# Will this change to a Trainium2 kernel pass its check?

The kernel runs 3 model parts in a row (pe, gru, lumina) on the 8 cores of one Trainium2 chip. It is written with Tile and Bass and kept as a source tree under src/, which a build step joins into one file. The check builds it, runs it in the instruction-level simulator with the race detector on, and compares the outputs with a reference. The source before the change passes.

## The change

~~~diff
--- a/src/common/lanes.py
+++ b/src/common/lanes.py
@@ -1,12 +1,13 @@
 from contextlib import contextmanager
-ENGINES = ("tensor", "vector", "scalar", "gpsimd")
+ENGINES = ("tensor", "vector", "scalar", "gpsimd", "sync")
 class Lanes:
     def __init__(self, kit, name):
         self.kit, self.name = kit, name
-        self.sems = {e: kit.tc.alloc_semaphore(f"{name}_{e}") for e in ENGINES}
+        self.sems = {e: kit.tc.alloc_semaphore(f"{name}_{e}") for e in ENGINES[:4]}
         self.count = dict.fromkeys(ENGINES, 0)
         self.seen = {(a, b): 0 for a in ENGINES for b in ENGINES}
         self.last, self.unmarked = {}, {e: set() for e in ENGINES}
+        self.extra = []
     @contextmanager
     def section(self):
         done = {}
@@ -15,6 +16,8 @@
             for tensor, marks in self.last.items():
                 for engine, n in marks.items():
                     done.setdefault((self.sems[engine], n), []).append(self.kit.arena.placed[tensor][:])
+            for key, tile in self.extra:
+                done.setdefault(key, []).append(tile[:])
             assert not any(self.unmarked.values()), f"unmarked at the end: {self.unmarked}"
     def _waits(self, engine, after):
         need = {}
@@ -52,6 +55,10 @@
     def pool(self, method, *args, after=(), mark=True, **kwargs):
         after = [*after, ("gpsimd", self.count["gpsimd"])]
         return self._emit("gpsimd", method, after, mark, (), args, kwargs)
+    def sp(self, method, *args, after=(), **kwargs):
+        for other, n in self._waits("sync", after):
+            self.kit.nc.sync.wait_ge(self.sems[other], n)
+        return getattr(self.kit.nc.sync, method)(*args, **kwargs)
     def group(self, out, pairs, after=(), **kwargs):
         pairs = list(pairs)
         for i, (lhsT, rhs) in enumerate(pairs):
--- a/src/common/stream.py
+++ b/src/common/stream.py
@@ -16,6 +16,15 @@
         with self.kit.tc.tile_critical(name=f"load{self.n}", done={(sem, 16): [tile[:]] for sem in sems}):
             for sem, (out, src) in zip(sems, pieces):
                 queue.dma_start(out=out, in_=src).then_inc(sem, 16)
+    def load_in(self, L, items, after):
+        n = 0
+        for tile, parts in items:
+            for part in parts:
+                for out, src in _pieces(*part):
+                    sem = self.ring[n]
+                    n += 1
+                    L.sp("dma_start", out=out, in_=src, after=after).then_inc(sem, 16)
+                    L.extra.append(((sem, 16), tile))
 def _pieces(out, src):
     if len(out.shape) < 3:
         return [(out, src)]
--- a/src/lumina/front.py
+++ b/src/lumina/front.py
@@ -3,7 +3,7 @@
 from src.common.warm import warm
 from src.gru import outputs as gru_outputs
 from src.gru.config import SEQ
-from src.lumina import attention, heads
+from src.lumina import attention, heads, load, modulate
 from src.lumina.config import DH, HEADS, KD, KX, OWN, SPLIT, T, TT
 class Front:
     def __init__(self, kit):
@@ -26,10 +26,13 @@
     kit.exchange.gather(lu.nall[:], kit.gru.n[:].rearrange("p k t -> p (k t)"), "R p c -> S p R c", hold=True)
 def run(kit):
     f = Front(kit)
+    gains, late = modulate.gains(f.L), load.late_weights(kit)
     with f.L.section():
         tail = gru_outputs.other_steps(f.L, kit, [f.psum[:, 3], f.psum[:, 4]])
         warm(f.L, f.psum[:, 5], kit.lumina.wqkv[:, 0, 0:512], 6)
+        gains()
         heads.shape_input(f)
+        kit.stream.load_in(f.L, late, [f.ready[0]])
         heads.project(f)
         heads.rotate_and_root(f)
         heads.norm_and_turn(f)
--- a/src/lumina/modulate.py
+++ b/src/lumina/modulate.py
@@ -1,33 +1,44 @@
-from src.common.matmul import accumulate
 from src.common.names import ACTF, ALU, BF, F32, P
 from src.lumina.config import KD, MOD_TILES, MODS
-def silu_of_condition(kit):
-    nc, lu, arena = kit.nc, kit.lumina, kit.arena
-    lu.cols.turn(nc, arena.bank("lu_modbank", [P, 1024], BF), kit.const.ident)
-    cond = lu.cols.cols_of("cond")
-    work = arena.tile("lu_silu", [P, 3, KD], F32)
-    a, b, s = (work[:, i, :] for i in range(3))
-    nc.vector.tensor_scalar_min(a, cond, 0.0)
-    nc.vector.tensor_scalar_max(b, cond, 0.0)
-    nc.scalar.activation(out=a, in_=a, func=ACTF.Exp)
-    nc.scalar.activation(out=b, in_=b, func=ACTF.Exp, scale=-1.0)
-    nc.vector.tensor_tensor(out=b, in0=a, in1=b, op=ALU.add)
-    nc.vector.reciprocal(b, b)
-    nc.vector.tensor_tensor(out=s, in0=a, in1=b, op=ALU.mult)
-    lu.silu = arena.tile("lu_silub", [P, KD], BF)
-    nc.vector.tensor_tensor(out=lu.silu[:], in0=s, in1=cond, op=ALU.mult)
-def modulate(kit):
-    nc, lu, arena = kit.nc, kit.lumina, kit.arena
-    bank = arena.bank("lu_modbank", [P, MOD_TILES], F32)
-    for m in range(MOD_TILES):
-        accumulate(kit, bank[:, m : m + 1], ((lu.wmod[:, k, P * m : P * m + P], lu.silu[:, k : k + 1]) for k in range(KD)))
-    own = arena.tile("lu_modown", [P, MOD_TILES], F32)
-    nc.vector.tensor_tensor(out=own[:], in0=bank[:], in1=lu.cols.cols_of("b_mod"), op=ALU.add)
-    lu.mods = arena.tile("lu_mods", [P, 8, MOD_TILES], F32)
-    kit.exchange.gather(lu.mods[:], own[:], "R p m -> S p R m")
-    lu.more = arena.tile("lu_more", [P, 2, KD], F32)
-    for i, m in enumerate((1, 4)):
-        nc.vector.tensor_scalar_add(lu.more[:, i, :], mod(kit, m), 1.0)
+class Modulation:
+    def __init__(self, kit, L):
+        arena = kit.arena
+        self.kit, self.L, self.m = kit, L, 0
+        self.work = arena.tile("lu_silu", [P, 3, KD], F32)
+        self.silu = arena.tile("lu_silub", [P, KD], BF)
+        self.own = arena.tile("lu_modown", [P, MOD_TILES], F32)
+    def silu_of_condition(self, bank, after):
+        L, cols = self.L, self.kit.lumina.cols
+        turned = L.turn(bank[:, : cols.n], cols.rows[:], after=after, mark=True)
+        read = L.dve("tensor_copy", out=cols.cols[:], in_=bank[:, : cols.n], after=[turned])
+        cond = cols.cols_of("cond")
+        a, b, s = (self.work[:, i, :] for i in range(3))
+        low = L.dve("tensor_scalar_min", a, cond, 0.0, after=[read])
+        high = L.dve("tensor_scalar_max", b, cond, 0.0)
+        low = L.act("activation", out=a, in_=a, func=ACTF.Exp, after=[low])
+        high = L.act("activation", out=b, in_=b, func=ACTF.Exp, scale=-1.0, after=[high])
+        mark = L.dve("tensor_tensor", out=b, in0=a, in1=b, op=ALU.add, after=[low, high])
+        mark = L.dve("reciprocal", b, b, after=[mark])
+        mark = L.dve("tensor_tensor", out=s, in0=a, in1=b, op=ALU.mult, after=[mark])
+        self.ready = L.dve("tensor_tensor", out=self.silu[:], in0=s, in1=cond, op=ALU.mult, after=[mark])
+        return read
+    def piece(self, bank, n, after):
+        w = self.kit.lumina.wmod
+        for m in range(self.m, self.m + n):
+            pairs = [(w[:, k, P * m : P * m + P], self.silu[:, k : k + 1]) for k in range(KD)]
+            self.mark = self.L.group(bank[:, m : m + 1], pairs, after=[self.ready, *after])
+        self.m += n
+    def finish(self, bank):
+        assert self.m == MOD_TILES
+        return self.L.dve("tensor_tensor", out=self.own[:], in0=bank, in1=self.kit.lumina.cols.cols_of("b_mod"), op=ALU.add, after=[self.mark])
+    def gather(self):
+        lu = self.kit.lumina
+        lu.mods = self.kit.arena.tile("lu_mods", [P, 8, MOD_TILES], F32)
+        self.kit.exchange.gather(lu.mods[:], self.own[:], "R p m -> S p R m")
+def gains(L):
+    lu = L.kit.lumina
+    lu.more = L.kit.arena.tile("lu_more", [P, 2, KD], F32)
+    return lambda: [L.dve("tensor_scalar_add", lu.more[:, i, :], mod(L.kit, m), 1.0) for i, m in enumerate((1, 4))]
 def mod(kit, m):
     assert 0 <= m < MODS
     return kit.lumina.mods[:].rearrange("p r i -> p (r i)")[:, KD * m : KD * m + KD]
--- a/src/lumina/plan.py
+++ b/src/lumina/plan.py
@@ -2,7 +2,7 @@
 from src.common.lay import lay, lay_banks
 from src.lumina.config import D, DH, FF, HEADS, KD, KF, KX, MOD_TILES, OWN, QKV, T
 BUFS = [
-    *lay(54 * KB, ("lu_wmod", KD * MOD_TILES * 128 * 2, "setup", "lu_mod")),
+    *lay(54 * KB, ("lu_wmod", KD * MOD_TILES * 128 * 2, "setup", "pe_attn")),
     *lay(
         86 * KB,
         ("lu_wqkv", KD * QKV * 2, "gru_drive", "lu_qkv"),
@@ -19,7 +19,7 @@
         ("lu_yT", KD * OWN * 2, "lu_out", "lu_out"),
         ("lu_mix", 8 * 2 * OWN * 2, "lu_qkv", "lu_swap"),
     ),
-    *lay(22 * KB, ("lu_wgu", KD * 2 * FF * 2, "gru_steps", "lu_ffn")),
+    *lay(22 * KB, ("lu_wgu", KD * 2 * FF * 2, "lu_enter", "lu_ffn")),
     *lay(
         196 * KB,
         ("lu_nall", 8 * KX * OWN * 2, "gru_drive", "lu_qkv"),
@@ -63,7 +63,6 @@
     *lay(189 * KB + 512, ("lu_sums", KD * OWN * 4, "lu_out", "lu_out")),
 ]
 BANKS = [
-    *lay_banks(2, ("lu_modbank", 1, "lu_mod", "lu_mod")),
     *lay_banks(0, ("lu_front", 8, "lu_qkv", "lu_attn")),
     *lay_banks(0, ("lu_back", 4, "lu_oproj", "lu_spread")),
     *lay_banks(0, ("lu_mlp", 5, "lu_ffn", "lu_ffn"), ("lu_mlp2", 3, "lu_ffn", "lu_ffn")),
--- a/src/memory.py
+++ b/src/memory.py
@@ -3,7 +3,7 @@
 from src.lumina import plan as lumina_plan
 from src.pe import plan as pe_plan
 STAGES = (
-    "setup pe_norm pe_qkv pe_attn lu_mod pe_swap pe_oproj pe_up pe_down pe_out gru_drive gru_steps gru_out "
+    "setup pe_norm pe_qkv pe_attn pe_swap pe_oproj pe_up pe_down pe_out gru_drive gru_steps gru_out "
     "lu_enter lu_qkv lu_attn lu_swap lu_oproj lu_spread lu_ffn lu_reduce lu_out"
 ).split()
 CONSTANTS = lay(
@@ -22,13 +22,13 @@
     ("pe_low", 2 * 8, "pe_norm", "pe_attn"),
     ("pe_inv", 2 * 16, "pe_norm", "pe_attn"),
     ("pe_bias", 3 * 4, "pe_norm", "pe_attn"),
-    ("lu_rows", 256, "setup", "lu_mod"),
-    ("lu_cols", 21 * 4, "setup", "lu_mod"),
-    ("lu_silu", 3 * 12 * 4, "setup", "lu_mod"),
-    ("lu_silub", 12 * 2, "setup", "lu_mod"),
-    ("lu_modown", 9 * 4, "lu_mod", "pe_swap"),
+    ("lu_rows", 256, "setup", "pe_attn"),
+    ("lu_cols", 21 * 4, "setup", "pe_attn"),
+    ("lu_silu", 3 * 12 * 4, "setup", "pe_attn"),
+    ("lu_silub", 12 * 2, "setup", "pe_attn"),
+    ("lu_modown", 9 * 4, "setup", "pe_swap"),
     ("lu_mods", 72 * 4, "setup", "lu_out"),
-    ("lu_more", 24 * 4, "lu_mod", "lu_out"),
+    ("lu_more", 24 * 4, "lu_enter", "lu_out"),
     ("lu_root", 2 * 24, "lu_qkv", "lu_qkv"),
     ("lu_trig", 2 * 2 * 32 * 2, "setup", "gru_steps"),
     ("lu_gains", 2 * 64 * 2, "setup", "gru_steps"),
--- a/src/pe/ffn.py
+++ b/src/pe/ffn.py
@@ -1,18 +1,31 @@
 from src.common.names import ACTF, ALU, P
 from src.pe.config import FF, KD, KF
+FIRST = 6
 def up(b):
     L, pe = b.L, b.kit.pe
     b.gelu = []
     part = FF // 4
     scaled = L.dve("tensor_tensor", out=pe.bias_down[:], in0=pe.cols.cols_of("b_down"), in1=pe.cols.cols_of("ls_m"), op=ALU.mult)
-    for m in range(KF):
+    slots = [b.banks.take() for _ in range(FIRST)]
+    for k in range(KD):
+        for m, (slot, bank, free) in enumerate(slots):
+            w, at = pe.wup[P * m // part], P * m % part
+            flags = dict(start=k == 0, stop=k == KD - 1, after=[b.h2_ready[k], *free], mark=k == KD - 1)
+            mark = L.pe("matmul", bank, lhsT=w[:, k, at : at + P], rhs=b.h2[:, k, :], **flags)
+            if k == KD - 1:
+                _gelu(b, m, slot, bank, mark)
+    for m in range(FIRST, KF):
         w, at = pe.wup[P * m // part], P * m % part
         slot, bank, free = b.banks.take()
-        mark = L.group(bank, ((w[:, k, at : at + P], b.h2[:, k, :]) for k in range(KD)), after=[*b.h2_ready, *free])
-        b.gelu.append(L.act("activation", out=b.hid[:, m], in_=bank, func=ACTF.Gelu_apprx_tanh, bias=pe.cols.col("b_up", m), after=[mark]))
-        b.banks.give(slot, b.gelu[-1])
-        if m < KD:
-            b.shifted = L.dve("tensor_scalar", out=pe.x1[:, m], in0=pe.x1[:, m], scalar1=pe.bias_down[:, m : m + 1], scalar2=None, op0=ALU.add, after=[scaled])
+        mark = L.group(bank, ((w[:, k, at : at + P], b.h2[:, k, :]) for k in range(KD)), after=free)
+        _gelu(b, m, slot, bank, mark)
+        if m - FIRST < KD:
+            x1 = pe.x1[:, m - FIRST]
+            b.shifted = L.dve("tensor_scalar", out=x1, in0=x1, scalar1=pe.bias_down[:, m - FIRST : m - FIRST + 1], scalar2=None, op0=ALU.add, after=[scaled])
+def _gelu(b, m, slot, bank, mark):
+    bias = b.kit.pe.cols.col("b_up", m)
+    b.gelu.append(b.L.act("activation", out=b.hid[:, m], in_=bank, func=ACTF.Gelu_apprx_tanh, bias=bias, after=[mark]))
+    b.banks.give(slot, b.gelu[-1])
 def down(b):
     L, pe = b.L, b.kit.pe
     part = KF // 8
--- a/src/pe/finish.py
+++ b/src/pe/finish.py
@@ -17,14 +17,13 @@
         self.free = [self.L.dve("tensor_copy", out=out, in_=self.bank[:HALF, :512], after=[mark])]
 def send(kit):
     pe = kit.pe
-    out = kit.outs[0][:, :].rearrange("(t s j) f -> s t j f", s=8, j=SPAN)
-    for t in range(TILES):
-        half, at = divmod(t * SPAN, HALF)
-        kit.nc.sync.dma_start(out=out[0, t], in_=pe.ytok[at : at + SPAN, half])
     pe.sent = ToRank0(kit, "pe", [2, HALF, D], "a p f -> p a f")
     pe.sent.send(pe.ytok[:])
 def store(kit):
     out = kit.outs[0][:, :].rearrange("(t s j) f -> s t j f", s=8, j=SPAN)
+    for t in range(TILES):
+        half, at = divmod(t * SPAN, HALF)
+        kit.nc.gpsimd.dma_start(out=out[0, t], in_=kit.pe.ytok[at : at + SPAN, half])
     def write(queue, parts):
         rows = parts.rearrange("s a (t j) f -> s (a t) j f", j=SPAN)
         for t in range(TILES):
--- a/src/pe/front.py
+++ b/src/pe/front.py
@@ -1,10 +1,12 @@
 from src.common.lanes import Lanes, Ring
 from src.common.names import BF, F32, P
+from src.lumina.modulate import Modulation
 from src.pe import attention, norm, qkv
 from src.pe.config import CHUNKS, D, HEADS, KD, SPAN, T, TILES
 UNITS = attention.UNITS
 EARLY = 1
 AHEAD = ((4, 3, 3, 3, 3), (3, 3, 3, 2, 2), (3, 3, 3, 2, 2), (2, 2, 1, 1, 1), (1, 1, 1, 1, 1), (0,) * 5)
+MOD_UNITS = (1, 2, 3)
 class Front:
     def __init__(self, kit):
         arena, pe = kit.arena, kit.pe
@@ -29,6 +31,8 @@
         self.smax = Ring([self.psum[:, 6], self.psum[:, 7]])
         self.free = {bank: [] for bank in range(8)}
         self.stats, self.evac = {}, {}
+        self.mod = Modulation(kit, self.L)
+        self.modbank = self.psum[:, 4, 300:309]
         self.projected, self.ready = {}, {}
         self.reduced, self.joined, self.row, self.exp, self.mixed, self.divided = {}, {}, {}, {}, {}, {}
     def bf16(self, bank):
@@ -45,11 +49,13 @@
         qkv.fold_norm(f)
         qkv.fill_rows(f)
         qkv.trig_tables(f)
+        f.free[4] = [f.mod.silu_of_condition(f.bf16(4), f.free[4])]
         todo = _maxima(f)
         _project(f, 0, turn=(2, 3, 4, 5), stats=(4, 5))
         _project(f, 1, turn=(6, 7, 8, 9), stats=(6, 7, 8, 9))
         _project(f, 2, todo=todo)
         _attend(f, todo)
+    return f.mod
 def _project(f, c, turn=(), todo=None, stats=()):
     turn = list(turn)
     for t in stats[::2]:
@@ -103,10 +109,14 @@
                 next(todo)
             if pair == 1 and u > 1 and u % HEADS:
                 attention.store(f, u - 2)
+            if u in MOD_UNITS and pair == 0:
+                f.mod.piece(f.modbank, 3, f.free[4])
             if u and pair >= 1:
                 attention.mix(f, u - 1, pair - 1)
         if u:
             attention.divide(f, u - 1)
+        if u == MOD_UNITS[-1]:
+            f.free[4] = [f.mod.finish(f.modbank)]
     for i in range(attention.unit(last)[4]):
         attention.mix(f, last, i)
     attention.divide(f, last)
--- a/src/pe/outproj.py
+++ b/src/pe/outproj.py
@@ -26,17 +26,11 @@
 def second_norm(b):
     L, pe = b.L, b.kit.pe
     centered, root = b.norm.center(2)
+    rstd = b.norm.rstd(1)
     b.h2_ready = []
-    half = KD // 2
-    gained = [L.dve("tensor_scalar_mul", b.c[:, k], b.c[:, k], pe.cols.col("g_m", k), after=[*centered, b.norm.squared]) for k in range(KD)]
-    for i in range(2):
-        here = slice(half * i, half * i + half)
-        mark = L.dve("tensor_tensor", out=b.c[:, here], in0=b.c[:, here], in1=b.norm.rstd(half), op=ALU.mult, after=[root, *gained])
-        for k in range(half * i, half * i + half):
-            bias = pe.cols.col("b_m", k)
-            if k % 4:
-                done = L.act("activation", out=b.h2[:, k], in_=b.c[:, k], func=ACTF.Identity, bias=bias, after=[mark])
-            else:
-                done = L.dve("tensor_scalar_add", b.h2[:, k], b.c[:, k], bias, after=[mark])
-            b.h2_ready.append(done)
+    for k in range(KD):
+        gain, bias = pe.cols.col("g_m", k), pe.cols.col("b_m", k)
+        c = b.c[:, k]
+        mark = L.dve("scalar_tensor_tensor", out=c, in0=c, scalar=gain, in1=rstd[:, 0], op0=ALU.mult, op1=ALU.mult, after=[root, *centered, b.norm.squared])
+        b.h2_ready.append(L.act("activation", out=b.h2[:, k], in_=c, func=ACTF.Identity, bias=bias, after=[mark]))
 
--- a/src/schedule.py
+++ b/src/schedule.py
@@ -7,7 +7,6 @@
 from src.lumina import front as lu_front
 from src.lumina import load as lu_load
 from src.lumina import mlp as lu_mlp
-from src.lumina import modulate as lu_modulate
 from src.lumina import rope as lu_rope
 from src.pe import back as pe_back
 from src.pe import finish as pe_finish
@@ -29,15 +28,15 @@
     lu_load.small_loads(kit)
     kit.stream.load(lu_load.mod_weights(kit))
     kit.stream.load(pe_load.early_weights(kit))
-    pe_front.run(kit)
+    mod = pe_front.run(kit)
     kit.stream.load(pe_load.own_rows(kit, pid))
     kit.stream.load(pe_load.late_weights(kit))
     pe_outproj.swap(kit)
     pe_norm.own_residual(kit)
     gru_load.small_loads(kit)
     gru_drive.first_state(kit)
-    lu_modulate.silu_of_condition(kit)
-    lu_modulate.modulate(kit)
+    mod.gather()
+    kit.tc.no_sync_barrier()
     lu_load.trig_loads(kit)
     lu_rope.tables(kit)
     kit.stream.load(pe_load.up_weights(kit, "pe_wup2", 2))
@@ -47,7 +46,6 @@
     kit.stream.load(lu_load.early_weights(kit), depth=4)
     gru_run.run(kit)
     pe_finish.send(kit)
-    kit.stream.load(lu_load.late_weights(kit), depth=4)
 def lumina_layer(kit):
     lu_front.gather(kit)
     kit.tc.no_sync_barrier()
~~~

## Review

The diff moves modulation into the section of src/pe/front.py, on bank 4 columns 300:309 of the front's psum. Nothing has been read yet. Question from that hunk: which calls write and read bank 4 before and during the attention units, and how does the free dictionary order them?

~~~text
$ cat -n src/pe/front.py | sed -n '1,80p'
1	from src.common.lanes import Lanes, Ring
2	from src.common.names import BF, F32, P
3	from src.pe import attention, norm, qkv
4	from src.pe.config import CHUNKS, D, HEADS, KD, SPAN, T, TILES
5	UNITS = attention.UNITS
6	EARLY = 1
7	AHEAD = ((4, 3, 3, 3, 3), (3, 3, 3, 2, 2), (3, 3, 3, 2, 2), (2, 2, 1, 1, 1), (1, 1, 1, 1, 1), (0,) * 5)
8	class Front:
9	    def __init__(self, kit):
10	        arena, pe = kit.arena, kit.pe
11	        self.kit, self.L = kit, Lanes(kit, "front")
12	        self.psum = arena.bank("pe_front", [P, 8, 512], F32)
13	        self.work = arena.tile("pe_stats", [P, TILES, 16], F32)
14	        nrm = arena.tile("pe_nrm", [P, 4, D], BF)
15	        self.nrm = Ring([nrm[:, i] for i in range(4)])
16	        self.hT = arena.tile("pe_hT", [P, KD, T], BF)
17	        self.raw = arena.tile("pe_raw", [P, 2, T], BF)
18	        turned = arena.tile("pe_turned", [P, 2, 2, 512], BF)
19	        self.turned = Ring([turned[:, i] for i in range(2)])
20	        self.bias = arena.tile("pe_bias", [P, 3], F32)
21	        self.cos, self.sin = arena.tile("pe_cos", [P, T], BF), arena.tile("pe_sin", [P, T], BF)
22	        self.pT = arena.tile("pe_pT", [P, 2, TILES, 512], BF)
23	        self.mixn = arena.tile("pe_mixn", [P, 2, 4, P], BF)
24	        self.small = arena.tile("pe_small", [P, 2, 4, 4], F32)
25	        self.low = arena.tile("pe_low", [P, 2, 4], BF)
26	        self.inverse = arena.tile("pe_inv", [P, 2, 4], F32)
27	        pe.mixT = arena.tile("pe_mixT", [P, 8, TILES, SPAN], BF)
28	        self.turn = Ring([self.bf16(0), self.bf16(1)])
29	        self.smax = Ring([self.psum[:, 6], self.psum[:, 7]])
30	        self.free = {bank: [] for bank in range(8)}
31	        self.stats, self.evac = {}, {}
32	        self.projected, self.ready = {}, {}
33	        self.reduced, self.joined, self.row, self.exp, self.mixed, self.divided = {}, {}, {}, {}, {}, {}
34	    def bf16(self, bank):
35	        return self.psum[:, bank].bitcast(BF)
36	def run(kit):
37	    f = Front(kit)
38	    qkv.head_tiles(f)
39	    with f.L.section():
40	        f.L.act("preload_act_table_set", "natural_log_exp_and_others", mark=False)
41	        norm.rows(f, (0, 1))
42	        norm.turn(f, 0)
43	        norm.turn(f, 1)
44	        norm.rows(f, (2, 3))
45	        qkv.fold_norm(f)
46	        qkv.fill_rows(f)
47	        qkv.trig_tables(f)
48	        todo = _maxima(f)
49	        _project(f, 0, turn=(2, 3, 4, 5), stats=(4, 5))
50	        _project(f, 1, turn=(6, 7, 8, 9), stats=(6, 7, 8, 9))
51	        _project(f, 2, todo=todo)
52	        _attend(f, todo)
53	def _project(f, c, turn=(), todo=None, stats=()):
54	    turn = list(turn)
55	    for t in stats[::2]:
56	        norm.rows(f, (t, t + 1))
57	    def between(n=2):
58	        if turn:
59	            norm.turn(f, turn.pop(0))
60	        for _ in range(n if todo else 0):
61	            next(todo)
62	    at, n = CHUNKS[c]
63	    for i in range(2):
64	        qkv.project(f, i, c)
65	        if (i, c) == (0, 0):
66	            qkv.join_bias(f)
67	        qkv.store_raw(f, i, c)
68	        between()
69	    for i in range(2):
70	        qkv.rotate(f, i, c)
71	        for t in range(n // P // 2):
72	            qkv.values(f, c, n // P // 2 * i + t)
73	            between(1 if n == 512 else 2)
74	    qkv.store_values(f, c)
75	    while turn:
76	        norm.turn(f, turn.pop(0))
77	def _maxima(f):
78	    for u in range(EARLY):
79	        for j in range(2):
80	            for i in range(4):
~~~

Those lines show free[bank] starts empty and the new silu is to run between trig_tables and _project. Question: how do the functions in qkv called here use banks 4 and others, and which free marks do they set and wait on?

~~~text
$ cat -n src/pe/qkv.py | sed -n '1,80p'
1	from src.common.names import ACTF, ALU, BF, P
2	from src.pe.config import CHUNKS, HEADS, KD, T, TILES
3	def head_tiles(f):
4	    L, pe, arena = f.L, f.kit.pe, f.kit.arena
5	    pe.q = [arena.tile("pe_q", [P, T], BF, h, HEADS) for h in range(HEADS)]
6	    pe.k = [arena.tile("pe_k", [P, T], BF, h, HEADS) for h in range(HEADS)]
7	    pe.v65 = arena.tile("pe_v65", [P, TILES, HEADS, 65], BF)
8	def fill_rows(f):
9	    L, pe = f.L, f.kit.pe
10	    for tile in (*pe.k, *pe.q):
11	        L.pool("memset", tile[64:P, :], 0.0)
12	    for tile in pe.k:
13	        L.pool("memset", tile[64:65, :], 1.0)
14	    f.filled = L.pool("memset", pe.v65[:, :, :, 64:65], 1.0)
15	def fold_norm(f):
16	    L, pe = f.L, f.kit.pe
17	    bank = f.psum[:, 5]
18	    f.weights = []
19	    for i, w in enumerate(pe.wqkv):
20	        mark = L.group(bank[:, i : i + 1], [(w[:, k, :], pe.first[:, 1, k : k + 1]) for k in range(KD)])
21	        gain = pe.first[:, 0, :, None].to_broadcast([P, KD, P])
22	        op = L.pool if i else L.dve
23	        f.weights.append(op("tensor_tensor", out=w[:], in0=w[:], in1=gain, op=ALU.mult, after=[mark]))
24	    f.free[5] = [mark]
25	def join_bias(f):
26	    L, cols = f.L, f.kit.pe.cols
27	    bank = f.bf16(4)
28	    turned = L.turn(bank[:, : cols.n], cols.rows[:], mark=True)
29	    mark = L.dve("tensor_copy", out=cols.cols[:], in_=bank[:, : cols.n], after=[turned])
30	    for i, name in enumerate(("b_q", "b_k", "b_v")):
31	        done = L.dve("tensor_tensor", out=f.bias[:, i : i + 1], in0=f.psum[:, 5, i : i + 1], in1=cols.col(name), op=ALU.add, after=[mark, *f.free[5]])
32	    f.free[4], f.free[5] = [mark], [done]
33	    f.biased = done
34	def wide_trig(kit):
35	    pe = kit.pe
36	    pe.wide = kit.arena.tile("pe_trig128", [P, 2, TILES, HEADS, 32, 2], BF)
37	    for i in range(2):
38	        for h in range(HEADS):
39	            for two in range(2):
40	                kit.nc.gpsimd.tensor_copy(out=pe.wide[:, i, :, h, :, two], in_=pe.trig[:, i])
41	def trig_tables(f):
42	    L, wide = f.L, f.kit.pe.wide
43	    for i, table in enumerate((f.cos, f.sin)):
44	        banks = f.psum[:, (6, 2)[i] : (6, 2)[i] + 2].rearrange("p b n -> p (b n)").bitcast(BF)
45	        for t in range(TILES):
46	            mark = L.turn(banks[:, P * t : P * t + P], wide[:, i, t].rearrange("p h i two -> p (h i two)"), mark=t == TILES - 1)
47	        src = banks[:, :T].rearrange("f (t p) -> f p t", p=P)
48	        f.trig = L.act("copy", out=table[:].rearrange("f (p t) -> f p t", t=TILES), in_=src, after=[mark])
49	        for bank in range(2):
50	            f.free[(6, 2)[i] + bank] = [f.trig]
51	    f.smax.free = [f.free[6], f.free[7]]
52	def project(f, i, c):
53	    at, n = CHUNKS[c]
54	    bank = f.psum[:, 2 + i]
55	    tiles = [f.evac[t] for t in range(at // P, (at + n) // P)]
56	    pairs = [(f.kit.pe.wqkv[i][:, k, :], f.hT[:, k, at : at + n]) for k in range(KD)]
57	    f.projected[i] = f.L.group(bank[:, :n], pairs, after=[*tiles, f.weights[i], *f.free[2 + i]])
58	def store_raw(f, i, c):
59	    at, n = CHUNKS[c]
60	    out, bias = f.raw[:, i, at : at + n], f.bias[:, i : i + 1]
61	    done = f.L.act("activation", out=out, in_=f.psum[:, 2 + i, :n], func=ACTF.Identity, bias=bias, after=[f.projected[i], f.biased])
62	    f.free[2 + i] = [done]
63	def rotate(f, i, c):
64	    L, pe = f.L, f.kit.pe
65	    at, n = CHUNKS[c]
66	    cols = slice(at, at + n)
67	    (raw,) = f.free[2 + i]
68	    slot, work, free = f.turned.take()
69	    straight, crossed = work[:, 0], work[:, 1]
70	    bank = f.psum[:, 4]
71	    mark = L.pe("matmul", bank[:, :n], lhsT=f.kit.const.turn[:], rhs=f.raw[:, i, cols], start=True, stop=True, after=[raw, *f.free[4]], mark=True)
72	    a = L.pool("tensor_tensor", out=straight[:, :n], in0=f.raw[:, i, cols], in1=f.cos[:, cols], op=ALU.mult, after=[raw, f.trig, *free])
73	    b = L.dve("tensor_tensor", out=crossed[:, :n], in0=bank[:, :n], in1=f.sin[:, cols], op=ALU.mult, after=[mark, f.trig, *free])
74	    f.free[4] = [b]
75	    for h, out in enumerate((pe.q, pe.k)[i]):
76	        rows = slice(64 * h, 64 * h + 64)
77	        done = L.dve("tensor_tensor", out=out[0:64, cols], in0=straight[rows, :n], in1=crossed[rows, :n], op=ALU.add, after=[a, b])
78	    f.turned.give(slot, done)
79	    f.ready[i, c] = done
80	def values(f, c, i):
~~~

The first lines of src/pe/front.py left the attention loop unseen. Question from the hunk that places piece at pair 0 of units 1, 2 and 3: what does that loop issue around it, and which banks and marks do attention calls there pass?

~~~text
$ cat -n src/pe/front.py | sed -n '77,118p'
77	def _maxima(f):
78	    for u in range(EARLY):
79	        for j in range(2):
80	            for i in range(4):
81	                yield attention.scores_max(f, u, i, j)
82	    late = None
83	    for u, (c, _) in enumerate(UNITS):
84	        for n, (i, j) in enumerate((i, j) for i in range(CHUNKS[c][1] // P) for j in range(2 if u < EARLY else 0, 3)):
85	            if n == 3 and late is not None:
86	                yield attention.place_max(f, late)
87	                late = None
88	            yield attention.scores_max(f, u, i, j)
89	        attention.join_max(f, u)
90	        late = u
91	    yield attention.place_max(f, late)
92	    while True:
93	        yield None
94	def _attend(f, todo):
95	    f.scores = Ring([f.psum[:, 0:2], f.psum[:, 2:4]], [f.turn.free[0] + f.turn.free[1], f.free[2] + f.free[3]])
96	    last = len(UNITS) - 1
97	    for u in range(last + 1):
98	        while u not in f.row:
99	            next(todo)
100	        for pair in range(TILES // 2):
101	            attention.scores(f, u, pair)
102	            for _ in range(AHEAD[u][pair]):
103	                next(todo)
104	            if pair == 1 and u > 1 and u % HEADS:
105	                attention.store(f, u - 2)
106	            if u and pair >= 1:
107	                attention.mix(f, u - 1, pair - 1)
108	        if u:
109	            attention.divide(f, u - 1)
110	    for i in range(attention.unit(last)[4]):
111	        attention.mix(f, last, i)
112	    attention.divide(f, last)
113	    attention.store(f, last)
~~~

The section and the Lanes object were seen in src/pe/front.py by name. Question from the lanes hunk: how do after, mark, seen and the done dictionary work for group, turn and the new sync queue path?

~~~text
$ cat -n src/common/lanes.py | sed -n '1,80p'
1	from contextlib import contextmanager
2	ENGINES = ("tensor", "vector", "scalar", "gpsimd")
3	class Lanes:
4	    def __init__(self, kit, name):
5	        self.kit, self.name = kit, name
6	        self.sems = {e: kit.tc.alloc_semaphore(f"{name}_{e}") for e in ENGINES}
7	        self.count = dict.fromkeys(ENGINES, 0)
8	        self.seen = {(a, b): 0 for a in ENGINES for b in ENGINES}
9	        self.last, self.unmarked = {}, {e: set() for e in ENGINES}
10	    @contextmanager
11	    def section(self):
12	        done = {}
13	        with self.kit.tc.tile_critical(name=self.name, done=done):
14	            yield self
15	            for tensor, marks in self.last.items():
16	                for engine, n in marks.items():
17	                    done.setdefault((self.sems[engine], n), []).append(self.kit.arena.placed[tensor][:])
18	            assert not any(self.unmarked.values()), f"unmarked at the end: {self.unmarked}"
19	    def _waits(self, engine, after):
20	        need = {}
21	        for other, n in after:
22	            if n > self.seen[engine, other]:
23	                need[other] = max(n, need.get(other, 0))
24	        for other, n in need.items():
25	            self.seen[engine, other] = n
26	        return list(need.items())
27	    def _emit(self, engine, method, after, mark, operands, args, kwargs):
28	        waits = self._waits(engine, after)
29	        issuer = getattr(self.kit.nc, engine)
30	        attach = 0 if engine == "tensor" else 1
31	        for other, n in waits[attach:]:
32	            issuer.wait_ge(self.sems[other], n)
33	        ins = getattr(issuer, method)(*args, **kwargs)
34	        for other, n in waits[:attach]:
35	            ins.wait_op(self.sems[other], n, "sem-ge")
36	        names = self.unmarked[engine]
37	        names.update(ap.tensor.name for ap in (*args, *kwargs.values(), *operands) if hasattr(ap, "tensor"))
38	        if not mark:
39	            return None
40	        ins.then_inc(self.sems[engine], 1)
41	        self.count[engine] += 1
42	        for name in names:
43	            self.last.setdefault(name, {})[engine] = self.count[engine]
44	        names.clear()
45	        return (engine, self.count[engine])
46	    def pe(self, method, *args, after=(), mark=False, **kwargs):
47	        return self._emit("tensor", method, after, mark, (), args, kwargs)
48	    def dve(self, method, *args, after=(), mark=True, **kwargs):
49	        return self._emit("vector", method, after, mark, (), args, kwargs)
50	    def act(self, method, *args, after=(), mark=True, **kwargs):
51	        return self._emit("scalar", method, after, mark, (), args, kwargs)
52	    def pool(self, method, *args, after=(), mark=True, **kwargs):
53	        after = [*after, ("gpsimd", self.count["gpsimd"])]
54	        return self._emit("gpsimd", method, after, mark, (), args, kwargs)
55	    def group(self, out, pairs, after=(), **kwargs):
56	        pairs = list(pairs)
57	        for i, (lhsT, rhs) in enumerate(pairs):
58	            last = i == len(pairs) - 1
59	            mark = self.pe("matmul", out, lhsT=lhsT, rhs=rhs, start=i == 0, stop=last, after=after if i == 0 else (), mark=last, **kwargs)
60	        return mark
61	    def turn(self, out, in_, after=(), mark=False):
62	        rows, base = in_.shape[0], in_.base_partition()
63	        ident = self.kit.const.ident[base : base + rows, base : base + rows]
64	        return self.pe("transpose", out=out, in_=in_, identity=ident, after=after, mark=mark)
65	class Ring:
66	    def __init__(self, bufs, free=None):
67	        self.bufs = bufs
68	        self.free = free or [[] for _ in bufs]
69	        self.at = -1
70	    def take(self):
71	        self.at = (self.at + 1) % len(self.bufs)
72	        return self.at, self.bufs[self.at], self.free[self.at]
73	    def give(self, at, *marks):
74	        self.free[at] = list(marks)
~~~

The earlier listing of src/pe/qkv.py has join_bias transpose into bank 4 at line 28 with no after, so by src/common/lanes.py Lanes adds no wait there, while the new silu leaves a vector read of bank 4 recorded in free[4]. Question raised by lines 55 and 57: where are evac, stats and the chunks set, so that project's waits can be placed against that read?

~~~text
$ grep -rnE 'evac|f\.stats|^CHUNKS|free\[4\]|f\.trig|join_bias|psum\[:, 4|bf16\(' src/pe
src/pe/norm.py:19:        f.stats[t] = _scale(f, t, root)
src/pe/norm.py:31:    slot, mark = f.stats[t]
src/pe/norm.py:38:    f.evac[t] = L.act("copy", out=out, in_=src, after=[last])
src/pe/norm.py:39:    f.turn.give(at, f.evac[t])
src/pe/config.py:10:CHUNKS = ((0, 256), (256, 512), (768, 512))
src/pe/front.py:28:        self.turn = Ring([self.bf16(0), self.bf16(1)])
src/pe/front.py:31:        self.stats, self.evac = {}, {}
src/pe/front.py:34:    def bf16(self, bank):
src/pe/front.py:66:            qkv.join_bias(f)
src/pe/attention.py:24:    row = f.bf16(5)
src/pe/attention.py:45:    done.append(f.L.group(f.psum[:, 4, 65 * i : 65 * i + 65], pairs, after=[f.exp[u], f.ready[2, 2], *f.free[4]]))
src/pe/attention.py:49:    bank = f.psum[:, 4, : 65 * tiles].rearrange("p (t e) -> p t e", e=65)
src/pe/attention.py:55:    f.free[4] = [f.divided[u]]
src/pe/attention.py:60:    bank = f.bf16(5)
src/pe/qkv.py:25:def join_bias(f):
src/pe/qkv.py:27:    bank = f.bf16(4)
src/pe/qkv.py:32:    f.free[4], f.free[5] = [mark], [done]
src/pe/qkv.py:48:        f.trig = L.act("copy", out=table[:].rearrange("f (p t) -> f p t", t=TILES), in_=src, after=[mark])
src/pe/qkv.py:50:            f.free[(6, 2)[i] + bank] = [f.trig]
src/pe/qkv.py:55:    tiles = [f.evac[t] for t in range(at // P, (at + n) // P)]
src/pe/qkv.py:70:    bank = f.psum[:, 4]
src/pe/qkv.py:71:    mark = L.pe("matmul", bank[:, :n], lhsT=f.kit.const.turn[:], rhs=f.raw[:, i, cols], start=True, stop=True, after=[raw, *f.free[4]], mark=True)
src/pe/qkv.py:72:    a = L.pool("tensor_tensor", out=straight[:, :n], in0=f.raw[:, i, cols], in1=f.cos[:, cols], op=ALU.mult, after=[raw, f.trig, *free])
src/pe/qkv.py:73:    b = L.dve("tensor_tensor", out=crossed[:, :n], in0=bank[:, :n], in1=f.sin[:, cols], op=ALU.mult, after=[mark, f.trig, *free])
src/pe/qkv.py:74:    f.free[4] = [b]
src/pe/qkv.py:84:    f.values = L.group(f.psum[:, 5, P * i : P * i + P], pairs, after=[f.evac[t], f.weights[2], *f.free[5]])
~~~

The previous reads named norm.rows and norm.turn but did not show them. Question from src/pe/front.py lines 55 to 61: which engine marks does src/pe/norm.py make the tensor engine wait for, and on which engine is each hT evacuation emitted?

~~~text
$ cat -n src/pe/norm.py | sed -n '1,70p'
1	from src.common.names import ALU, BF, P
2	from src.common.norms import inverse_root
3	from src.common.transposes import turn_block
4	from src.pe.config import D, EPS, HALF, KD, OWN
5	def rows(f, tiles):
6	    L, x, work = f.L, f.kit.pe.x, f.work
7	    parts = D // 512
8	    marks = {}
9	    for i, t in enumerate(tiles):
10	        for j in range(parts):
11	            mark = L.dve("bn_stats", out=work[:, t, 6 * j : 6 * j + 6], in_=x[t][:, 512 * j : 512 * j + 512])
12	        marks[t] = mark
13	        if i:
14	            _join(f, tiles[i - 1], marks)
15	    _join(f, tiles[-1], marks)
16	    first, last = tiles[0], tiles[-1] + 1
17	    root = inverse_root(L, work[:, first:last, 14], work[:, first:last, 13], EPS, 1.0, [marks[tiles[-1]]])
18	    for t in tiles:
19	        f.stats[t] = _scale(f, t, root)
20	def _scale(f, t, root):
21	    at, out, free = f.nrm.take()
22	    mean, rstd = f.work[:, t, 12:13], f.work[:, t, 14:15]
23	    x = f.kit.pe.x[t]
24	    return at, f.L.dve("tensor_scalar", out=out, in0=x[:], scalar1=mean, scalar2=rstd, op0=ALU.subtract, op1=ALU.mult, after=[root, *free])
25	def _join(f, t, marks):
26	    work = f.work
27	    marks[t] = f.L.dve("bn_aggr", out=work[:, t, 12:14], in_=work[:, t, 0 : 6 * (D // 512)], after=[marks[t]])
28	def turn(f, t):
29	    L = f.L
30	    at, bank, free = f.turn.take()
31	    slot, mark = f.stats[t]
32	    src = f.nrm.bufs[slot].rearrange("t (p k) -> t k p", k=KD)
33	    for k in range(KD):
34	        last = L.turn(bank[:, P * k : P * k + P], src[:, k, :], after=[mark, *free], mark=k == KD - 1)
35	    f.nrm.give(slot, last)
36	    out = f.hT[:, :, P * t : P * t + P]
37	    src = bank.rearrange("p (k t) -> p k t", k=KD)
38	    f.evac[t] = L.act("copy", out=out, in_=src, after=[last])
39	    f.turn.give(at, f.evac[t])
40	def own_residual(kit):
41	    nc, pe, arena = kit.nc, kit.pe, kit.arena
42	    pe.xT = arena.tile("pe_xT", [P, KD, OWN], BF)
43	    for half in range(2):
44	        bank = arena.bank("pe_turn", [P, KD, HALF], BF, part=half)
45	        for k in range(KD):
46	            turn_block(kit, bank[:, k, :], pe.xown[:, half, P * k : P * k + P])
47	        nc.vector.tensor_copy(out=pe.xT[:, :, HALF * half : HALF * half + HALF], in_=bank[:])
~~~

The attention loop order at src/pe/front.py lines 100 to 109 is known, and the grep printed single bank lines of src/pe/attention.py (24, 45, 49, 60), but not the functions around them. Question: does any of them write bank 4 at columns 300:309 or restart accumulation in that bank while the modulation sums live there?

~~~text
$ cat -n src/pe/attention.py | sed -n '1,80p'
1	from src.common.names import ACTF, ALU, AX, P
2	from src.pe.config import CHUNKS, HEADS, SCALE, SPAN, TILES
3	UNITS = [(c, h) for c in (1, 2, 0) for h in range(HEADS)]
4	def unit(u):
5	    c, h = UNITS[u]
6	    at, n = CHUNKS[c]
7	    return c, h, at, n, n // P
8	def scores_max(f, u, i, j):
9	    L, pe = f.L, f.kit.pe
10	    c, h, at, n, tiles = unit(u)
11	    key, width = CHUNKS[j]
12	    slot, bank, free = f.smax.take()
13	    q = pe.q[h][:, at + P * i : at + P * i + P]
14	    mark = L.pe("matmul", bank[:, :width], lhsT=q, rhs=pe.k[h][:, key : key + width], start=True, stop=True, after=[f.ready[0, c], f.ready[1, j], f.filled, *free], mark=True)
15	    f.reduced[u] = L.dve("tensor_reduce", out=f.small[:, u % 2, i, j : j + 1], in_=bank[:, :width], axis=AX.X, op=ALU.max, after=[mark])
16	    f.smax.give(slot, f.reduced[u])
17	def join_max(f, u):
18	    tiles = unit(u)[4]
19	    out, parts = f.low[:, u % 2, :tiles], f.small[:, u % 2, :tiles, 0:3]
20	    f.joined[u] = f.L.dve("tensor_reduce", out=out, in_=parts, axis=AX.X, op=ALU.max, negate=True, after=[f.reduced[u]])
21	def place_max(f, u):
22	    L = f.L
23	    c, h, at, n, tiles = unit(u)
24	    row = f.bf16(5)
25	    for i in range(tiles):
26	        turned = L.turn(row[64:65, P * i : P * i + P], f.low[:, u % 2, i : i + 1], after=[f.joined[u], *f.free[5]], mark=i == tiles - 1)
27	    f.row[u] = L.act("copy", out=f.kit.pe.q[h][64:65, at : at + n], in_=row[64:65, :n], after=[turned])
28	    f.free[5] = [f.row[u]]
29	def scores(f, u, pair):
30	    L, pe = f.L, f.kit.pe
31	    c, h, at, n, tiles = unit(u)
32	    slot, bank, free = f.scores.take()
33	    for i in range(2):
34	        key = P * (2 * pair + i)
35	        mark = L.pe("matmul", bank[:, i, :n], lhsT=pe.k[h][:, key : key + P], rhs=pe.q[h][:, at : at + n], start=True, stop=True, after=[f.row[u], *free], mark=i == 1)
36	    out = f.pT[:, u % 2, 2 * pair : 2 * pair + 2, :n]
37	    f.exp[u] = L.act("activation", out=out, in_=bank[:, :, :n], func=ACTF.Exp, scale=SCALE, after=[mark, *f.mixed.get(u - 2, [])])
38	    f.scores.give(slot, f.exp[u])
39	def mix(f, u, i):
40	    c, h, at, n, tiles = unit(u)
41	    done = f.mixed.setdefault(u, [])
42	    if i >= tiles or len(done) > i:
43	        return
44	    pairs = [(f.pT[:, u % 2, t, P * i : P * i + P], f.kit.pe.v65[:, t, h, :]) for t in range(TILES)]
45	    done.append(f.L.group(f.psum[:, 4, 65 * i : 65 * i + 65], pairs, after=[f.exp[u], f.ready[2, 2], *f.free[4]]))
46	def divide(f, u):
47	    L = f.L
48	    c, h, at, n, tiles = unit(u)
49	    bank = f.psum[:, 4, : 65 * tiles].rearrange("p (t e) -> p t e", e=65)
50	    inverse = f.inverse[:, u % 2, :tiles]
51	    mark = L.dve("reciprocal", inverse, bank[:, :, 64], after=f.mixed[u])
52	    shape = [P, tiles, 64]
53	    out = f.mixn[:, c % 2, :tiles, 64 * h : 64 * h + 64]
54	    f.divided[u] = L.dve("tensor_tensor", out=out, in0=bank[:, :, 0:64], in1=inverse[:, :, None].to_broadcast(shape), op=ALU.mult, after=[mark])
55	    f.free[4] = [f.divided[u]]
56	def store(f, u):
57	    L = f.L
58	    c, h, at, n, tiles = unit(u)
59	    first = at // P
60	    bank = f.bf16(5)
61	    for i in range(tiles):
62	        mark = L.turn(bank[:, P * i : P * i + P], f.mixn[:, c % 2, i, :], after=[f.divided[u - 1], f.divided[u], *f.free[5]], mark=i == tiles - 1)
63	    src = bank[:, :n].rearrange("p (t s j) -> p s t j", s=8, j=SPAN)
64	    out = f.kit.pe.mixT[:, :, first : first + tiles, :]
65	    f.free[5] = [L.act("activation", out=out, in_=src, func=ACTF.Identity, bias=f.bias[:, 2:3], after=[mark])]
~~~

By src/pe/qkv.py lines 55 to 57, project(0, 0) waits on the scalar evacuations, weights[0] and f.trig, all emitted before the silu; in the lines just printed mix stays in columns 0 to 259 of bank 4. The transpose of join_bias, to which Lanes adds no wait, therefore stays open. Question: what does the documentation say the race detector counts as ordering between two engines?

~~~text
$ grep -rnE '[Rr]ace' docs
(library or docs, not printed)
~~~

The load_in hunk takes semaphores from self.ring at count 16 on the sync queue. Question from that hunk: how many semaphores does ring hold in src/common/stream.py, and who else increments or waits on them?

~~~text
$ cat -n src/common/stream.py | sed -n '1,45p'
1	from src.common.names import nbytes
2	PIECE = 4096
3	class Stream:
4	    def __init__(self, kit, queue, depth):
5	        self.kit, self.queue, self.n = kit, queue, 0
6	        self.ring = [kit.tc.alloc_semaphore(f"stream{i}") for i in range(depth)]
7	    def load(self, items, queue=None, depth=None):
8	        ring = self.ring[:depth]
9	        for tile, parts in items:
10	            pieces = [piece for part in parts for piece in _pieces(*part)]
11	            for first in range(0, len(pieces), len(ring)):
12	                self._start(tile, pieces[first : first + len(ring)], queue or self.queue, ring)
13	    def _start(self, tile, pieces, queue, ring):
14	        sems = [ring[(self.n + i) % len(ring)] for i in range(len(pieces))]
15	        self.n += len(pieces)
16	        with self.kit.tc.tile_critical(name=f"load{self.n}", done={(sem, 16): [tile[:]] for sem in sems}):
17	            for sem, (out, src) in zip(sems, pieces):
18	                queue.dma_start(out=out, in_=src).then_inc(sem, 16)
19	def _pieces(out, src):
20	    if len(out.shape) < 3:
21	        return [(out, src)]
22	    _, k, n = out.shape
23	    row = n * nbytes(out.dtype)
24	    if k * row <= PIECE:
25	        return [(out, src)]
26	    step = max(1, PIECE // row)
27	    return [(out[:, i : min(i + step, k)], src[:, i : min(i + step, k)]) for i in range(0, k, step)]
28	def whole(tile, src):
29	    return tile, [(tile[:], src)]
~~~

The silu hunk reads cols.rows and writes cols.cols, as join_bias does at src/pe/qkv.py lines 28 and 29. Question: where are n, rows and cols set, so that the columns of bank 4 touched by each of the two transposes can be compared?

~~~text
$ grep -rnE 'self\.n\b|self\.rows|self\.cols|lu\.cols|pe\.cols = |Cols\(|Columns\(|def late_weights|late_weights|"lu_wgu"|"lu_wdown|ring\[' src
src/pe/finish.py:6:        self.L, self.pe, self.bank, self.n, self.free = L, kit.pe, bank, 0, []
src/pe/finish.py:9:        if self.n == 4:
src/pe/finish.py:11:        half, part = divmod(self.n, 2)
src/pe/finish.py:12:        self.n += 1
src/pe/load.py:14:    pe.cols = Columns(nc, arena, nc.gpsimd, "pe_rows", "pe_cols", [(v, ins[f"pe_{v}"]) for v in VECTORS])
src/pe/load.py:47:def late_weights(kit):
src/gru/load.py:7:    gru.cols = Columns(nc, arena, nc.gpsimd, "gru_rows", "gru_cols", [(v, ins[f"gru_{v}"]) for v in VECTORS])
src/schedule.py:34:    kit.stream.load(pe_load.late_weights(kit))
src/schedule.py:50:    kit.stream.load(lu_load.late_weights(kit), depth=4)
src/common/stream.py:5:        self.kit, self.queue, self.n = kit, queue, 0
src/common/stream.py:8:        ring = self.ring[:depth]
src/common/stream.py:14:        sems = [ring[(self.n + i) % len(ring)] for i in range(len(pieces))]
src/common/stream.py:15:        self.n += len(pieces)
src/common/stream.py:16:        with self.kit.tc.tile_critical(name=f"load{self.n}", done={(sem, 16): [tile[:]] for sem in sems}):
src/common/columns.py:9:        self.n = n
src/common/columns.py:10:        self.rows = arena.tile(rows_buf, [n, P], BF)
src/common/columns.py:11:        self.cols = arena.tile(cols_buf, [P, n], F32)
src/common/columns.py:14:            queue.dma_start(out=self.rows[at : at + k, :], in_=ap[:].rearrange("(k p) -> k p", p=P))
src/common/columns.py:16:        nc.tensor.transpose(out=bank[:, : self.n], in_=self.rows[:], identity=ident[: self.n, : self.n])
src/common/columns.py:17:        nc.vector.tensor_copy(out=self.cols[:], in_=bank[:, : self.n])
src/common/columns.py:21:        return self.cols[:, at + i : at + i + 1]
src/common/columns.py:24:        return self.cols[:, at : at + k]
src/lumina/modulate.py:6:    lu.cols.turn(nc, arena.bank("lu_modbank", [P, 1024], BF), kit.const.ident)
src/lumina/modulate.py:7:    cond = lu.cols.cols_of("cond")
src/lumina/modulate.py:25:    nc.vector.tensor_tensor(out=own[:], in0=bank[:], in1=lu.cols.cols_of("b_mod"), op=ALU.add)
src/lumina/plan.py:11:    *lay(6 * KB, ("lu_wdown", KF * D * 2, "gru_drive", "lu_out")),
src/lumina/plan.py:22:    *lay(22 * KB, ("lu_wgu", KD * 2 * FF * 2, "gru_steps", "lu_ffn")),
src/lumina/load.py:8:    kit.lumina.cols = Columns(kit.nc, kit.arena, kit.nc.gpsimd, "lu_rows", "lu_cols", vectors)
src/lumina/load.py:31:    lu.wdown = arena.tile("lu_wdown", [P, KF, D], BF)
src/lumina/load.py:34:def late_weights(kit):
src/lumina/load.py:36:    lu.wgu = kit.arena.tile("lu_wgu", [P, KD, 2, FF], BF)
~~~

The documentation grep did not show the detector's rule. In the silu hunk and src/pe/qkv.py lines 28 and 29 each transpose and copy covers bank columns 0 to cols.n, so both start at column 0. Question: where does the library define its race checker, and what ordering between engines does it accept for PSUM?

~~~text
$ grep -rnE 'race_detect|RaceDetect|race detector|happens.before|vector clock|Race condition|race condition' lib/concourse
(library or docs, not printed)
~~~

In src/common/stream.py load_in indexes ring by n without wrapping, and the ring's depth is still unread. The grep pointed to src/lumina/load.py lines 34 to 36 for the late weights. Question: into how many pieces does that tile split, given its parts?

~~~text
$ cat -n src/lumina/load.py | sed -n '1,45p'
1	from src.common.columns import Columns
2	from src.common.names import BF, P
3	from src.common.stream import whole
4	from src.lumina.config import D, DH, FF, KD, KF, MOD_TILES, QKV, SPLIT, T
5	def small_loads(kit):
6	    ins = kit.ins
7	    vectors = [("cond", ins["lumina_cond"][0, :]), ("b_mod", ins["lumina_b_mod"])]
8	    kit.lumina.cols = Columns(kit.nc, kit.arena, kit.nc.gpsimd, "lu_rows", "lu_cols", vectors)
9	def trig_loads(kit):
10	    nc, ins, lu, arena = kit.nc, kit.ins, kit.lumina, kit.arena
11	    lu.trig = arena.tile("lu_trig", [P, 2, T // P, DH // 2], BF)
12	    lu.gains = arena.tile("lu_gains", [P, 2, DH], BF)
13	    for i, name in enumerate(("cos", "sin")):
14	        nc.gpsimd.dma_start(out=lu.trig[:, i], in_=ins[f"lumina_{name}"][:, :].rearrange("(t p) i -> p t i", p=P))
15	    for i, name in enumerate(("g_qn", "g_kn")):
16	        nc.gpsimd.dma_start(out=lu.gains[:, i], in_=ins[f"lumina_{name}"][:].partition_broadcast(P))
17	def mod_weights(kit):
18	    lu = kit.lumina
19	    lu.wmod = kit.arena.tile("lu_wmod", [P, KD, MOD_TILES * P], BF)
20	    return [whole(lu.wmod, kit.ins["lumina_w_mod"][:, :].rearrange("(k p) n -> p k n", p=P))]
21	def early_weights(kit):
22	    ins, lu, arena = kit.ins, kit.lumina, kit.arena
23	    out = []
24	    lu.wqkv = arena.tile("lu_wqkv", [P, KD, QKV], BF)
25	    srcs = [ins[f"lumina_w_{w}"][:, :].rearrange("(k p) n -> p k n", p=P) for w in "qkv"]
26	    n = QKV // 3
27	    out.append((lu.wqkv, [(lu.wqkv[:, :, n * i : n * i + n], src) for i, src in enumerate(srcs)]))
28	    rows = ins["lumina_w_o"][:, :].rearrange("(r a p) n -> p (r a) n", a=2, p=SPLIT)
29	    lu.wo = [arena.tile("lu_wo", [SPLIT, 8, D], BF, i, 2) for i in range(2)]
30	    out += [whole(tile, rows[:, 8 * i : 8 * i + 8]) for i, tile in enumerate(lu.wo)]
31	    lu.wdown = arena.tile("lu_wdown", [P, KF, D], BF)
32	    out.append(whole(lu.wdown, ins["lumina_w_down"][:, :].rearrange("(k p) n -> p k n", p=P)))
33	    return out
34	def late_weights(kit):
35	    ins, lu = kit.ins, kit.lumina
36	    lu.wgu = kit.arena.tile("lu_wgu", [P, KD, 2, FF], BF)
37	    srcs = [ins[f"lumina_w_{w}"][:, :].rearrange("(k p) n -> p k n", p=P) for w in ("gate", "up")]
38	    return [(lu.wgu, [(lu.wgu[:, :, i], src) for i, src in enumerate(srcs)])]
~~~

The last results gave the detector's location, not its ordering rule, and listed two source parts for lu_wgu without the ring depth or the piece count; both stay open. The decisive lines are src/pe/qkv.py 28 and the silu copy in the diff. Does the check report the unordered read and overwrite of PSUM bank 4?

## Verdict

1. The change puts silu_of_condition into the pe front section before _project. It transposes into bank 4 from column 0, copies that out on vector, and stores the copy's mark in free[4].
2. Before, bank 4 had no earlier user in the section, so join_bias (src/pe/qkv.py:28) transposed into it with no after. The diff leaves that line alone. It overwrites columns from 0, which the vector copy reads, and line 32 replaces free[4] without reading it.
3. Between the two on tensor stands project(0, 0). qkv.py:55-57 waits on evac 0 and 1 (scalar, norm.py:38), weights[0] (vector, qkv.py:23) and f.trig (scalar, line 48). All are emitted before the copy. join_bias precedes between() in front.py:64-68, so no later turn adds a wait. lanes.py:27-35 adds none by itself. Nothing orders the vector read before the tensor overwrite, even if timing likely separates them.
4. Modulation sums in columns 300:309: piece waits on free[4]; mix and divide use at most columns 0 to 259 (attention.py:45, 49), and finish replaces free[4] with a later vector mark. Closed for those columns.
5. Open: ring depth and other increments against load_in's count 16, the new lu_wgu and lu_wmod lifetimes, the reordered output store, and the pe up and second_norm rewrites. They weigh less than step 3, which likely makes the detector report a data race.

Forecast: data race.

## The check

~~~text
tile_stack_pe_gru_lumina.py: 45 modules, 1797 lines
E   concourse.bass_interp.WorkerRaceCondition: Worker process crashed during simulation: 1 (exit code 1), 2 (exit code 1), 3 (exit code 1), 4 (exit code 1), 5 (exit code 1), 6 (exit code 1), 7 (exit code 1), 8 (exit code 1)
E   Worker 1 raised bass_rust.PsumBankConflict: PSUM bank conflict (core 0): PE WRITE(pe_front_0_271) and the earlier DVE READ(pe_front_0_271) both use PSUM bank 4, partitions 0-31, and nothing orders them: the earlier instruction is DVE instruction #23 and engine PE is only synchronized with DVE instructions through #22. Two engines may not access one 2048-byte PSUM bank within the same 32-partition quadrant at the same time, reads included and whether or not their bytes overlap (here partitions 0-127 on DVE and 0-127 on PE): the bank is one single-ported RAM per partition and the hardware does not arbitrate. On trn2 the NEFF runs to completion and NRT reports TRAINIUM_NC_ERROR_TYPE_PSUM_COLLISION (NRT_EXEC_COMPLETED_WITH_ERR, code 1004), a colliding read can return corrupted data and a colliding Activation or DVE write is mostly dropped; measured for every pairing of a PE write, an Activation read or write and a DVE read or write in one block, clean across quadrants and across banks. Order the two with a semaphore wait, or put them on different banks. (neuron-cc's scheduler fences 
E   Prior Instruction I-395 : DVE TensorCopy wait:S[front_tensor]>=8 out=[dt.float32@lu_cols_208_set:[[21, 128], [1, 21]]] in=[dt.bfloat16@pe_front_0_271_set+4096:[[8192, 128], [1, 21]]]  update:S[front_vector]++1 layer=timed_kernel
E   Current Instruction I-424 :  PE Matmult wait:S[DMASW0_88]>=32 out=[dt.bfloat16@pe_front_0_271_set+4096:[[8192, 128], [1, 83]]] in=[dt.bfloat16@ident_100_set:[[128, 83], [1, 83]], dt.bfloat16@pe_rows_121_set:[[128, 83], [1, 128]]] start_tensor_calc=True stop_tensor_calc=True is_transpose=True tile_size=(128, 128) tile_position=(0, 0)  update:S[front_tensor]++1 layer=timed_kernel
E   Prior READ AP: PhysicalAccessPattern(ap=[[8192, 128], [1, 21]], offset=4096, dtype=dt.bfloat16, dynamic_ap_info=None, memref='pe_front_0_271', memsetref='pe_front_0_271_set', shape_register=None, bass_ap=None)
E   Current WRITE AP: PhysicalAccessPattern(ap=[[8192, 128], [1, 83]], offset=4096, dtype=dt.bfloat16, dynamic_ap_info=None, memref='pe_front_0_271', memsetref='pe_front_0_271_set', shape_register=None, bass_ap=None)
E   Prior Instruction Traceback:
E     File "test_sim_stack_pe_gru_lumina.py", line 1161, in test_tile_stack_pe_gru_lumina
E       _rtest()
E     File "test_sim_stack_pe_gru_lumina.py", line 867, in test_tile_stack_pe_gru_lumina
E       _ret = tile_stack_pe_gru_lumina_kernel(tc, ins, outs)
E     File "src/main.py:20, in tile_stack_pe_gru_lumina_kernel
E       schedule__run(kit)
E     File "src/schedule.py:19, in schedule__run
E       schedule__pe_layer(kit)
E     File "src/schedule.py:31, in schedule__pe_layer
E       mod = pe_front__run(kit)
E     File "src/pe/front.py:52, in pe_front__run
E       f.free[4] = [f.mod.silu_of_condition(f.bf16(4), f.free[4])]
E     File "src/lumina/modulate.py:13, in silu_of_condition
E       read = L.dve("tensor_copy", out=cols.cols[:], in_=bank[:, : cols.n], after=[turned])
E     File "src/common/lanes.py:52, in dve
E       return self._emit("vector", method, after, mark, (), args, kwargs)
E     File "src/common/lanes.py:36, in _emit
E       ins = getattr(issuer, method)(*args, **kwargs)
E   Current Instruction Traceback:
E     File "test_sim_stack_pe_gru_lumina.py", line 1161, in test_tile_stack_pe_gru_lumina
E       _rtest()
E     File "test_sim_stack_pe_gru_lumina.py", line 867, in test_tile_stack_pe_gru_lumina
E       _ret = tile_stack_pe_gru_lumina_kernel(tc, ins, outs)
E     File "src/main.py:20, in tile_stack_pe_gru_lumina_kernel
E       schedule__run(kit)
E     File "src/schedule.py:19, in schedule__run
E       schedule__pe_layer(kit)
E     File "src/schedule.py:31, in schedule__pe_layer
E       mod = pe_front__run(kit)
E     File "src/pe/front.py:54, in pe_front__run
E       pe_front___project(f, 0, turn=(2, 3, 4, 5), stats=(4, 5))
E     File "src/pe/front.py:72, in pe_front___project
E       pe_qkv__join_bias(f)
...
E       return self._emit("tensor", method, after, mark, (), args, kwargs)
E     File "src/common/lanes.py:36, in _emit
E       ins = getattr(issuer, method)(*args, **kwargs)
E   (The other workers' errors are in this exception's `raised`, and on stderr.)
1 failed
~~~

## Finding the cause

The check confirmed the hazard: PE instruction I-424 overwrites bank 4 while DVE I-395 may still read it, with PE synchronized with DVE through 22 and the read being 23. The detector also counts accesses to other columns of one bank. Does passing free[4] to the transpose of join_bias let the kernel pass?

The message is a PsumBankConflict on bank 4 of pe_front: the DVE TensorCopy I-395 reads 21 columns in silu_of_condition (src/lumina/modulate.py:13), and the PE transpose I-424 from join_bias writes 83 columns from the same offset 4096. I-424 waits on DMASW0_88 alone; PE has followed DVE through instruction 22, and the copy is 23. The change set this off with the new line in src/pe/front.py, line 52, f.free[4] = [f.mod.silu_of_condition(...)], which makes bank 4 used before join_bias. The copy's mark is stored in free[4], but the transpose at src/pe/qkv.py:28 passes no after, since it was the bank's first user earlier. Line 32 of that file then replaces the mark.

~~~diff
--- a/src/pe/qkv.py
+++ b/src/pe/qkv.py
@@ -25,7 +25,7 @@
 def join_bias(f):
     L, cols = f.L, f.kit.pe.cols
     bank = f.bf16(4)
-    turned = L.turn(bank[:, : cols.n], cols.rows[:], mark=True)
+    turned = L.turn(bank[:, : cols.n], cols.rows[:], after=f.free[4], mark=True)
     mark = L.dve("tensor_copy", out=cols.cols[:], in_=bank[:, : cols.n], after=[turned])
     for i, name in enumerate(("b_q", "b_k", "b_v")):
         done = L.dve("tensor_tensor", out=f.bias[:, i : i + 1], in0=f.psum[:, 5, i : i + 1], in1=cols.col(name), op=ALU.add, after=[mark, *f.free[5]])
~~~

The transpose waits for the vector copy, so this bank conflict goes away and no cycle arises, as the copy needs only an earlier transpose. The kernel likely passes; the ring depth, the lu_wgu lifetime and the gpsimd output store, not read through, are what could still fail.

~~~text
tile_stack_pe_gru_lumina.py: 45 modules, 1797 lines
E   concourse.bass_interp.WorkerRaceCondition: Worker process crashed during simulation: 1 (exit code 1), 2 (exit code 1), 3 (exit code 1), 4 (exit code 1), 5 (exit code 1), 6 (exit code 1), 7 (exit code 1)
E   Worker 1 raised bass_rust.RaceCondition: Single-core race (core 0)
E   READ(lu_more_4791) without proper synchronization with prior op WRITE(lu_more_4791) which is DVE instruction #267, but this READ is only synchronized with DVE instructions through #265.
E   Prior Instruction I-4852 : DVE TensorScalarPtr wait:S[DMAHOSTGEN3_88]>=16 out=[dt.float32@lu_more_4791_set:[[24, 128], [1, 12]]] in=[dt.float32@lu_mods_1571_set+12:[[72, 128], [1, 12]], 1] op0=AluOpType.add reverse0=False op1=AluOpType.bypass reverse1=False apply_transpose=False is_tensor_scalar_addr=False is_scalar_tensor_tensor=False is_tensor_tensor_scan=False negate_second_output=False  update:S[lumina_vector]++1 layer=timed_kernel
E   Current Instruction I-4854 : DVE TensorScalarPtr wait:S[DMAHOSTGEN3_88]>=32 out=[dt.bfloat16@lu_hT_4779_set:[[3072, 128], [16, 8], [128, 2], [1, 16]]] in=[dt.bfloat16@lu_nall_4121_set:[[1536, 128], [192, 8], [1, 32]], dt.float32@lu_more_4791_set:[[24, 128], [1, 1]], dt.float32@lu_mods_1571_set:[[72, 128], [1, 1]]] op0=AluOpType.mult reverse0=False op1=AluOpType.add reverse1=False apply_transpose=False is_tensor_scalar_addr=False is_scalar_tensor_tensor=False is_tensor_tensor_scan=False negate_second_output=False  update:S[lumina_vector]++1 layer=timed_kernel
E   Prior WRITE AP: PhysicalAccessPattern(ap=[[24, 128], [1, 12]], offset=0, dtype=dt.float32, dynamic_ap_info=None, memref='lu_more_4791', memsetref='lu_more_4791_set', shape_register=None, bass_ap=None)
E   Current READ AP: PhysicalAccessPattern(ap=[[24, 128], [1, 1]], offset=0, dtype=dt.float32, dynamic_ap_info=None, memref='lu_more_4791', memsetref='lu_more_4791_set', shape_register=None, bass_ap=None)
E   Shadow view of prior WRITE:1840
E   Shadow view of current READ:1888
E   Prior Instruction Traceback:
E     File "test_sim_stack_pe_gru_lumina.py", line 1161, in test_tile_stack_pe_gru_lumina
E       _rtest()
E     File "test_sim_stack_pe_gru_lumina.py", line 867, in test_tile_stack_pe_gru_lumina
E       _ret = tile_stack_pe_gru_lumina_kernel(tc, ins, outs)
E     File "src/main.py:20, in tile_stack_pe_gru_lumina_kernel
E       schedule__run(kit)
E     File "src/schedule.py:21, in schedule__run
E       schedule__lumina_layer(kit)
E     File "src/schedule.py:53, in schedule__lumina_layer
E       lumina_front__run(kit)
E     File "src/lumina/front.py:33, in lumina_front__run
E       gains()
E     File "src/lumina/modulate.py:41, in <lambda>
E       return lambda: [L.dve("tensor_scalar_add", lu.more[:, i, :], lumina_modulate__mod(L.kit, m), 1.0) for i, m in enumerate((1, 4))]
E     File "src/common/lanes.py:52, in dve
E       return self._emit("vector", method, after, mark, (), args, kwargs)
E     File "src/common/lanes.py:36, in _emit
E       ins = getattr(issuer, method)(*args, **kwargs)
E   Current Instruction Traceback:
E     File "test_sim_stack_pe_gru_lumina.py", line 1161, in test_tile_stack_pe_gru_lumina
E       _rtest()
E     File "test_sim_stack_pe_gru_lumina.py", line 867, in test_tile_stack_pe_gru_lumina
E       _ret = tile_stack_pe_gru_lumina_kernel(tc, ins, outs)
E     File "src/main.py:20, in tile_stack_pe_gru_lumina_kernel
E       schedule__run(kit)
E     File "src/schedule.py:21, in schedule__run
E       schedule__lumina_layer(kit)
E     File "src/schedule.py:53, in schedule__lumina_layer
E       lumina_front__run(kit)
E     File "src/lumina/front.py:34, in lumina_front__run
...
E     File "src/common/lanes.py:36, in _emit
E       ins = getattr(issuer, method)(*args, **kwargs)
E   caused by RuntimeError: in instruction I-4854: OpDebugInfo(OpDebugInfoData { op_name: None, tensorizer_id: None, filename: Some("tile_stack_pe_gru_lumina.py"), lineno: Some(456), bass_funcname: Some("common_lanes__Lanes._emit"), kernel_name: Some("test_tile_stack_pe_gru_lumina:timed_kernel"), 
E   (The other workers' errors are in this exception's `raised`, and on stderr.)
1 failed
~~~

The first conflict no longer appears, and the kernel still fails: a DVE read of lu_more follows gains() with no wait for its mark. The traceback points to src/lumina/modulate.py line 41 and shape_input in src/lumina/front.py. Question: which lines of src/ read lu.more, mod or define shape_input?

~~~text
$ grep -rnE '\.more\b|lu_more|modulate|shape_input|shape\(|mod\(|gains\(' src
src/pe/front.py:3:from src.lumina.modulate import Modulation
src/pe/finish.py:11:        half, part = divmod(self.n, 2)
src/pe/finish.py:25:        half, at = divmod(t * SPAN, HALF)
src/pe/load.py:33:        half, at = divmod(t * SPAN, HALF)
src/gru/drive.py:23:        gate, tile = divmod(m, KD)
src/memory.py:31:    ("lu_more", 24 * 4, "lu_enter", "lu_out"),
src/lumina/front.py:6:from src.lumina import attention, heads, load, modulate
src/lumina/front.py:29:    gains, late = modulate.gains(f.L), load.late_weights(kit)
src/lumina/front.py:33:        gains()
src/lumina/front.py:34:        heads.shape_input(f)
src/lumina/modulate.py:38:def gains(L):
src/lumina/modulate.py:40:    lu.more = L.kit.arena.tile("lu_more", [P, 2, KD], F32)
src/lumina/modulate.py:41:    return lambda: [L.dve("tensor_scalar_add", lu.more[:, i, :], mod(L.kit, m), 1.0) for i, m in enumerate((1, 4))]
src/lumina/modulate.py:42:def mod(kit, m):
src/lumina/finish.py:7:from src.lumina.modulate import mod
src/lumina/finish.py:23:            mark = L.dve("tensor_tensor", out=sums[:, here], in0=src, in1=mod(kit, 5)[:, here, None].to_broadcast(half), op=ALU.mult, after=[mark])
src/lumina/back.py:7:from src.lumina.modulate import mod
src/lumina/back.py:30:            mark = L.dve("tensor_tensor", out=lu.x2[:, here], in0=out, in1=mod(kit, 2)[:, here, None].to_broadcast(half), op=ALU.mult, after=[mark])
src/lumina/back.py:37:        gained = L.dve("tensor_tensor", out=c[:], in0=c[:], in1=lu.more[:, 1, :, None].to_broadcast(shape), op=ALU.mult, after=[*centered, norm.squared])
src/lumina/back.py:39:        L.dve("tensor_tensor", out=lu.h2[:], in0=c[:], in1=mod(kit, 3)[:, :, None].to_broadcast(shape), op=ALU.add, after=[mark])
src/lumina/heads.py:5:from src.lumina.modulate import mod
src/lumina/heads.py:7:def shape_input(f):
src/lumina/heads.py:10:    gain, shift = lu.more[:, 0, :], mod(f.kit, 0)
~~~

The message names an engine read of lu_more while building lu_hT in shape_input. Question: how does shape_input in src/lumina/heads.py issue its operations, on which engines, and with which marks in after?

~~~text
$ cat -n src/lumina/heads.py | sed -n '1,50p'
1	from src.common.names import ACTF, ALU, BF, P
2	from src.common.norms import inverse_root
3	from src.gru.config import SEQ
4	from src.lumina.config import DH, EPS, HEADS, KD, KX, T, TT
5	from src.lumina.modulate import mod
6	QK = 2 * HEADS * DH
7	def shape_input(f):
8	    L, lu = f.L, f.kit.lumina
9	    nall = lu.nall[:].rearrange("p r (k i j) -> p k r i j", k=KX, j=SEQ)
10	    gain, shift = lu.more[:, 0, :], mod(f.kit, 0)
11	    f.ready = []
12	    for i in range(KD):
13	        out = f.hT[:, i].rearrange("p (i r j) -> p r i j", r=8, j=SEQ)
14	        g, s = gain[:, i : i + 1], shift[:, i : i + 1]
15	        if i % 3 == 2:
16	            done = L.act("activation", out=out, in_=nall[:, i % KX], func=ACTF.Identity, bias=s, scale=g)
17	        else:
18	            done = L.dve("tensor_scalar", out=out, in0=nall[:, i % KX], scalar1=g, scalar2=s, op0=ALU.mult, op1=ALU.add)
19	        f.ready.append(done)
20	def project(f):
21	    L, w = f.L, f.kit.lumina.wqkv
22	    f.projected = {}
23	    for k in range(KD):
24	        for t in range(TT):
25	            here = f.hT[:, k, P * t : P * t + P]
26	            flags = dict(start=k == 0, stop=k == KD - 1, after=[f.ready[k]], mark=k == KD - 1)
27	            f.projected[t, "qk"] = L.pe("matmul", f.psum[:, t, :QK], lhsT=here, rhs=w[:, k, :QK], **flags)
28	            f.projected[t, "v"] = L.pe("matmul", f.psum[:, (2, 7)[t], : QK // 2], lhsT=here, rhs=w[:, k, QK:], **flags)
29	def _views(f, t):
30	    return f.psum[:, t, :QK].rearrange("p (q h e) -> p q h e", q=2, h=HEADS), f.square[:, t], f.unit[:, t], f.root[:, t], f.crossed[:, t]
31	def squares(f, t, after):
32	    L = f.L
33	    qk, square, _, root, _ = _views(f, t)
34	    for q in range(2):
35	        for h in range(HEADS):
36	            mark = L.act("activation", out=square[:, q, h], in_=qk[:, q, h], func=ACTF.Square, accum_out=root[:, q, h : h + 1], after=[f.projected[t, "qk"], *after])
37	    f.rooted[t] = inverse_root(L, root, root, EPS, 1.0 / DH, [mark])
38	    f.values = L.act("copy", out=f.v[:, t], in_=f.psum[:, (2, 7)[t], : QK // 2], after=[f.projected[t, "v"]])
39	    return mark
40	def rotate(f, t, after):
41	    L, lu = f.L, f.kit.lumina
42	    qk, _, unit, _, crossed = _views(f, t)
43	    ready = [f.projected[t, "qk"], *after]
44	    table = lu.straight[:, t].rearrange("p q i two -> p q (i two)")[:, :, None, :].to_broadcast([P, 2, HEADS, DH])
45	    straight = L.dve("tensor_tensor", out=unit, in0=qk, in1=table, op=ALU.mult, after=ready)
46	    pairs = qk.rearrange("p q h (i two) -> p q h i two", two=2)
47	    out = crossed.rearrange("p q h (i two) -> p q h i two", two=2)
48	    for two in range(2):
49	        table = lu.crossed[:, t, :, None, :, two].to_broadcast([P, 2, HEADS, DH // 2])
50	        mark = L.dve("tensor_tensor", out=out[:, :, :, :, two], in0=pairs[:, :, :, :, 1 - two], in1=table, op=ALU.mult, after=ready)
~~~

The new code calls gains() in the section of src/lumina/front.py and discards the marks it returns. Question: how do the lines around that call in the changed file pass state such as f.ready, and where could the marks be kept?

~~~text
$ cat -n src/lumina/front.py | sed -n '1,50p'
1	from src.common.lanes import Lanes
2	from src.common.names import BF, F32, P
3	from src.common.warm import warm
4	from src.gru import outputs as gru_outputs
5	from src.gru.config import SEQ
6	from src.lumina import attention, heads, load, modulate
7	from src.lumina.config import DH, HEADS, KD, KX, OWN, SPLIT, T, TT
8	class Front:
9	    def __init__(self, kit):
10	        arena, lu = kit.arena, kit.lumina
11	        self.kit, self.L = kit, Lanes(kit, "lumina")
12	        self.psum = arena.bank("lu_front", [P, 8, 512], F32)
13	        self.hT = arena.tile("lu_hT", [P, KD, T], BF)
14	        shape = [P, TT, 2, HEADS, DH]
15	        self.square, self.unit, self.crossed = (arena.tile(f"lu_{n}", shape, F32) for n in ("square", "unit", "crossed2"))
16	        self.qk = arena.tile("lu_qk", shape, BF)
17	        self.root = arena.tile("lu_root", [P, TT, 2, HEADS], F32)
18	        self.v = arena.tile("lu_v", [P, TT, HEADS * DH], BF)
19	        self.qkT = arena.tile("lu_qkT", [DH, 2, HEADS, T], BF)
20	        self.p, self.pT = (arena.tile(f"lu_{n}", [P, HEADS, TT, T], BF) for n in ("p", "pT"))
21	        self.small = arena.tile("lu_small", [P, HEADS, 2, TT], F32)
22	        lu.mix = arena.tile("lu_mix", [SPLIT, 8, 2, OWN], BF)
23	def gather(kit):
24	    lu = kit.lumina
25	    lu.nall = kit.arena.tile("lu_nall", [P, 8, KX * OWN], BF)
26	    kit.exchange.gather(lu.nall[:], kit.gru.n[:].rearrange("p k t -> p (k t)"), "R p c -> S p R c", hold=True)
27	def run(kit):
28	    f = Front(kit)
29	    gains, late = modulate.gains(f.L), load.late_weights(kit)
30	    with f.L.section():
31	        tail = gru_outputs.other_steps(f.L, kit, [f.psum[:, 3], f.psum[:, 4]])
32	        warm(f.L, f.psum[:, 5], kit.lumina.wqkv[:, 0, 0:512], 6)
33	        gains()
34	        heads.shape_input(f)
35	        kit.stream.load_in(f.L, late, [f.ready[0]])
36	        heads.project(f)
37	        heads.rotate_and_root(f)
38	        heads.norm_and_turn(f)
39	        attention.attend(f, tail)
40	        assert SEQ * 2 == OWN
~~~

The forecast left the ring depth unread. The load_in code indexes self.ring from 0 without wrapping. Question: with which depth is the stream built, and where else are the stream's semaphores or load_in used?

~~~text
$ grep -rnE 'Stream\(|load_in|\.ring|depth|^(D|FF|KD|KF|OWN|SPLIT|MODS|MOD_TILES)\b' src
src/main.py:19:        kit.stream = Stream(kit, nc.sync, depth=16)
src/pe/config.py:7:OWN = TILES * SPAN
src/gru/config.py:3:KD = D // 128
src/schedule.py:46:    kit.stream.load(lu_load.early_weights(kit), depth=4)
src/common/stream.py:4:    def __init__(self, kit, queue, depth):
src/common/stream.py:6:        self.ring = [kit.tc.alloc_semaphore(f"stream{i}") for i in range(depth)]
src/common/stream.py:7:    def load(self, items, queue=None, depth=None):
src/common/stream.py:8:        ring = self.ring[:depth]
src/common/stream.py:19:    def load_in(self, L, items, after):
src/common/stream.py:24:                    sem = self.ring[n]
src/lumina/config.py:4:KD = D // 128
src/lumina/config.py:9:FF = 512
src/lumina/config.py:10:KF = FF // 128
src/lumina/config.py:11:OWN = T // 8
src/lumina/config.py:12:MODS = 6
src/lumina/config.py:13:MOD_TILES = MODS * KD // 8
src/lumina/config.py:16:SPLIT = HEADS * DH // 2
src/lumina/front.py:35:        kit.stream.load_in(f.L, late, [f.ready[0]])
~~~

The lines answered the questions: src/lumina/heads.py lines 16 and 18 read lu_more with no after, on scalar and vector, and src/lumina/front.py line 33 drops the marks. The stream depth is 16 in src/main.py line 19. Does handing mark 0 of gains() to both operations order these reads?

The message is a RaceCondition on lu_more: DVE I-4852, instruction 267, writes columns 0 to 11 from src/lumina/modulate.py:41, and DVE I-4854 reads column 0 in shape_input while synchronized with DVE only through 265. The change moved both tensor_scalar_add operations into the critical section of src/lumina/front.py; line 33, gains(), throws away their marks. Before, they were issued outside such a section with nc.vector, where Tile likely ordered them. Inside it, for vector and scalar operations src/common/lanes.py adds waits solely from after, and src/lumina/heads.py:18 (vector) and :16 (scalar) pass none, so neither engine waits for the write. Both read slice 0 of lu_more, written by the first mark; slice 1 is read in src/lumina/back.py:37, and for lu_more the section's done dictionary carries the last vector mark that touches the tile, which is later than that of the slice 1 write.

~~~diff
--- a/src/lumina/front.py
+++ b/src/lumina/front.py
@@ -30,8 +30,8 @@
     with f.L.section():
         tail = gru_outputs.other_steps(f.L, kit, [f.psum[:, 3], f.psum[:, 4]])
         warm(f.L, f.psum[:, 5], kit.lumina.wqkv[:, 0, 0:512], 6)
-        gains()
-        heads.shape_input(f)
+        gained = gains()
+        heads.shape_input(f, gained[:1])
         kit.stream.load_in(f.L, late, [f.ready[0]])
         heads.project(f)
         heads.rotate_and_root(f)
--- a/src/lumina/heads.py
+++ b/src/lumina/heads.py
@@ -4,7 +4,7 @@
 from src.lumina.config import DH, EPS, HEADS, KD, KX, T, TT
 from src.lumina.modulate import mod
 QK = 2 * HEADS * DH
-def shape_input(f):
+def shape_input(f, gained):
     L, lu = f.L, f.kit.lumina
     nall = lu.nall[:].rearrange("p r (k i j) -> p k r i j", k=KX, j=SEQ)
     gain, shift = lu.more[:, 0, :], mod(f.kit, 0)
@@ -13,9 +13,9 @@
         out = f.hT[:, i].rearrange("p (i r j) -> p r i j", r=8, j=SEQ)
         g, s = gain[:, i : i + 1], shift[:, i : i + 1]
         if i % 3 == 2:
-            done = L.act("activation", out=out, in_=nall[:, i % KX], func=ACTF.Identity, bias=s, scale=g)
+            done = L.act("activation", out=out, in_=nall[:, i % KX], func=ACTF.Identity, bias=s, scale=g, after=gained)
         else:
-            done = L.dve("tensor_scalar", out=out, in0=nall[:, i % KX], scalar1=g, scalar2=s, op0=ALU.mult, op1=ALU.add)
+            done = L.dve("tensor_scalar", out=out, in0=nall[:, i % KX], scalar1=g, scalar2=s, op0=ALU.mult, op1=ALU.add, after=gained)
         f.ready.append(done)
 def project(f):
     L, w = f.L, f.kit.lumina.wqkv
~~~

The first vector and the first scalar operation of shape_input wait for the write of lu_more slice 0, so this race goes away without a cycle. The kernel likely passes; what could still fail is later in the run, in the lu_wgu load inside the section or in the moved output store.

~~~text
tile_stack_pe_gru_lumina.py: 45 modules, 1797 lines
Relative error of output 0 in the simulator: 2.964e-03
Relative error of output 1 in the simulator: 3.948e-03
Relative error of output 2 in the simulator: 4.400e-03
1 passed
~~~

The fix was run again with one part left out at a time (lines of the changed kernel):
- src/lumina/front.py:33: needed; without it: E   TypeError: lumina_heads__shape_input() missing 1 required positional argument: 'gained'
- src/lumina/heads.py:7: needed; without it: E   TypeError: lumina_heads__shape_input() takes 1 positional argument but 2 were given
- src/lumina/heads.py:16: needed; without it: E   concourse.bass_interp.WorkerRaceCondition: Worker process crashed during simulation: 1 (exit code 1), 2 (exit code 1), 3 (exit code 1), 4 (exit code 1), 7 (exit code 1), 8 (exit code 1)
- src/lumina/heads.py:18: needed; without it: E   concourse.bass_interp.WorkerRaceCondition: Worker process crashed during simulation: 1 (exit code 1), 2 (exit code 1), 3 (exit code 1), 4 (exit code 1), 5 (exit code 1), 6 (exit code 1), 7 (exit c
- src/pe/qkv.py:28: needed; without it: E   concourse.bass_interp.WorkerRaceCondition: Worker process crashed during simulation: 1 (exit code 1), 2 (exit code 1), 3 (exit code 1), 4 (exit code 1), 5 (exit code 1), 6 (exit code 1), 7 (exit c

## Why

silu_of_condition makes vector read bank 4 of pe_front, and the join_bias transpose (src/pe/qkv.py:28) overwrote it without waiting on free[4]: PsumBankConflict, PE synchronized with DVE through 22, the read being 23. With that wait added, the next run raised RaceCondition on lu_more: src/lumina/front.py:33 dropped the marks of gains(), and shape_input passed no after. Handing on the first mark let the check pass; leaving out any one of the three waits brought a WorkerRaceCondition.

The first try slipped in its list of what could still fail: it left out lu_more, whose write had moved into the Lanes section.

In these versions, the join_bias transpose held without a wait while nothing earlier in its section used bank 4, failed once a vector read preceded it, and raised no conflict with that read's mark in after.

Read before the verdict: src/pe/front.py:1-80, src/pe/qkv.py:1-80, src/pe/front.py:77-118, src/common/lanes.py:1-80, src/pe/norm.py:1-70, src/pe/attention.py:1-80, src/common/stream.py:1-45, src/lumina/load.py:1-45.
